# Will this change to a Trainium2 kernel pass its check?

The kernel runs 3 model parts in a row (pythia1b, helium, granmoe) on the 8 cores of one Trainium2 chip. It is written with Tile and Bass and kept as a source tree under src/, which a build step joins into one file. The check builds it, runs it in the instruction-level simulator with the race detector on, and compares the outputs with a reference. The source before the change passes.

## The change

~~~diff
--- a/src/common/kit.py
+++ b/src/common/kit.py
@@ -12,7 +12,7 @@
         self.banks = [Bank(b) for b in range(8)]
         self.section, self.seen = None, {}
         self.stream = Stream(self)
-        self.small = {name: Count(self, "small_" + name, step=16) for name in ("gains", "trig", "rest")}
+        self.small = {name: Count(self, "small_" + name, step=16) for name in ("gains", "trig", "biases", "rest")}
         self.loaded, self.ports = {}, {}
     def all_counts(self):
         return [*self.counts.values(), *self.stream.slots, *self.small.values()]
--- a/src/common/vectors.py
+++ b/src/common/vectors.py
@@ -13,13 +13,13 @@
     for n, name in enumerate(("cos", "sin")):
         k.small["trig"].mark(k.act.dma_start(out=k.a["trig_raw"][:, :, n, :], in_=k.ins["pythia1b_" + name].rearrange("(n p) e -> p n e", p=P)))
 def load_rest(k):
-    count, raw = k.small["rest"], k.a["bias_raw"]
+    biases, count, raw = k.small["biases"], k.small["rest"], k.a["bias_raw"]
     for name, column in (("b_q", B_Q), ("b_k", B_K)):
         v = k.ins["pythia1b_" + name].rearrange("(t p) -> p t", p=P)
-        yield count.mark(k.sp.dma_start(out=raw[:, column : column + 2], in_=v, allow_slow_non_contiguous=True))
+        yield biases.mark(k.sp.dma_start(out=raw[:, column : column + 2], in_=v, allow_slow_non_contiguous=True))
     for name, column, width in (("b_v", B_V, 2), ("b_up", B_UP, 8), ("b_o", B_O, 2), ("b_down", B_DOWN, 2)):
         v = k.ins["pythia1b_" + name].rearrange("(p j) -> p j", p=P)
-        yield count.mark(k.sp.dma_start(out=raw[:, column : column + width], in_=v))
+        yield biases.mark(k.sp.dma_start(out=raw[:, column : column + width], in_=v))
     for n, name in enumerate(("cos", "sin")):
         yield count.mark(k.sp.dma_start(out=k.a["g_trig"][:, n, :], in_=k.ins["granmoe_" + name].broadcast_to([P, 32])))
     rank = k.sp.partition_id()
@@ -44,7 +44,7 @@
     k.release(3, k.gains_made)
 def widen_biases(k):
     raw, wide = k.a["bias_raw"], k.a["bias"]
-    k.hold(k.pool, k.small["rest"].now())
+    k.hold(k.pool, k.small["biases"].now())
     k.settle("pool", k.pool.tensor_copy(wide[:, :B_OUT], raw[:, :B_OUT]))
     total = k.pool.tensor_tensor(wide[:, B_OUT:], wide[:, B_O:B_DOWN], wide[:, B_DOWN:B_OUT], ALU.add)
     k.biases_made = k.done("pool", total)
--- /dev/null
+++ b/src/common/warm.py
@@ -0,0 +1,5 @@
+from src.common.shapes import P
+def warm(k, count, bank=0):
+    for _ in range(count):
+        k.pe.matmul(k.a.f32(bank, P, P), k.a["ident"], k.a["ones"], start=True, stop=True)
+
--- a/src/granmoe/body.py
+++ b/src/granmoe/body.py
@@ -1,19 +1,25 @@
 from src.common.exchange import sent
 from src.common.fold import rows_from_tiles
+from src.common.warm import warm
 from src.granmoe import attend, finish, project
 from src.helium import finish as h_finish
+IDLE = 6
 def decode(k):
     k.act.preload_act_table_set("natural_log_exp_and_others")
     squared = project.inputs(k, 0)
+    warm(k, 7, IDLE)
     project.root(k, 1, squared)
     project.keep(k, 2, project.products(k, 2))
-    scored = attend.scores(k, 3)
-    powers = attend.softmax(k, 3, scored)
+    warm(k, 11, IDLE)
+    powers = attend.softmax(k, 3, attend.scores(k, 3))
     k.hold(k.dve, sent(k, "part_a"))
+    warm(k, 10, IDLE)
     folded = [h_finish.fold(k, 0, 4)]
     attend.sums(k, (1, 2), powers)
-    k.part_z = attend.output(k, 0, attend.mix(k, 7))
+    mixed = attend.mix(k, 7)
+    warm(k, 6, IDLE)
+    k.part_z = attend.output(k, 0, mixed)
     folded.append(h_finish.fold(k, 1, 5))
-    k.piece_h = rows_from_tiles(k, "own_h", "piece_h", 6, "dve", *folded)
+    k.piece_h = rows_from_tiles(k, "own_h", "piece_h", IDLE, "dve", *folded)
     finish.residual(k, 4)
 
--- a/src/pythia1b/prompt.py
+++ b/src/pythia1b/prompt.py
@@ -1,11 +1,8 @@
 from src.common import vectors
-from src.common.shapes import P
+from src.common.warm import warm
 from src.granmoe import prepare
 from src.pythia1b import attend, mlp, norm, project, rope, spread
 UP_BANKS = (6, 7, 0, 2, 3, 4, 7, 0)
-def warm(k, count, bank=0):
-    for _ in range(count):
-        k.pe.matmul(k.a.f32(bank, P, P), k.a["ident"], k.a["ones"], start=True, stop=True)
 def front(k):
     k.h_a_ready, k.h_m_ready, k.hid_ready, k.turned = [None] * 16, [None] * 16, {}, []
     vectors.widen_biases(k)
@@ -13,7 +10,7 @@
     warm(k, 44)
     norm.emit(k)
     vectors.spread_gains(k)
-    warm(k, 20)
+    warm(k, 52)
 def projections(k):
     filled = {}
     for n in spread.ROW_ORDER:
~~~

## Review

The change splits the small_rest count into small_biases and small_rest, moves warm into its own file, and adds dummy matmuls into bank 6 during the granmoe decode. This read asks how the small counts and the Bank objects are kept in src/common/kit.py.

~~~text
$ cat -n src/common/kit.py | sed -n '1,80p'
1	from concourse import mybir
2	from src.common.order import ENGINES, Bank, Count, Section, hold
3	from src.common.stream import Stream
4	ALU = mybir.AluOpType
5	ACT = mybir.ActivationFunctionType
6	class Kit:
7	    def __init__(self, tc, arena, ins, outs):
8	        self.tc, self.nc, self.a, self.ins, self.outs = tc, tc.nc, arena, ins, outs
9	        self.pe, self.act, self.dve = tc.nc.tensor, tc.nc.scalar, tc.nc.vector
10	        self.pool, self.sp = tc.nc.gpsimd, tc.nc.sync
11	        self.counts = {name: Count(self, "count_" + name) for name in ENGINES}
12	        self.banks = [Bank(b) for b in range(8)]
13	        self.section, self.seen = None, {}
14	        self.stream = Stream(self)
15	        self.small = {name: Count(self, "small_" + name, step=16) for name in ("gains", "trig", "rest")}
16	        self.loaded, self.ports = {}, {}
17	    def all_counts(self):
18	        return [*self.counts.values(), *self.stream.slots, *self.small.values()]
19	    def open(self, name, ends=("pe", "act", "dve")):
20	        return Section(self, name, ends)
21	    def hold(self, engine, *marks):
22	        hold(self, engine, marks)
23	    def done(self, engine, inst):
24	        return self.counts[engine].mark(inst)
25	    def settle(self, engine, inst):
26	        mark = self.done(engine, inst)
27	        self.hold(getattr(self, engine), mark)
28	        return mark
29	    def now(self, engine):
30	        return self.counts[engine].now()
31	    def bank(self, number):
32	        self.hold(self.pe, *self.banks[number].free)
33	        self.banks[number].free = ()
34	    def release(self, number, *marks):
35	        self.banks[number].free += marks
~~~

Kit holds eight Bank objects, and k.bank makes the tensor engine wait on the free marks of a bank, while warm makes no such call. This read asks what src/common/vectors.py loads under each small count and what waits on small_rest there.

~~~text
$ cat -n src/common/vectors.py | sed -n '1,70p'
1	from concourse import bass
2	from src.common.kit import ALU
3	from src.common.shapes import OWN, P
4	from src.pythia1b.plan import B_DOWN, B_K, B_O, B_OUT, B_Q, B_UP, B_V
5	def load_gains(k):
6	    count = k.small["gains"]
7	    for n, name in enumerate(("g_a", "b_a", "g_m", "b_m")):
8	        v = k.ins["pythia1b_" + name].rearrange("(r c) -> r c", c=1024)
9	        count.mark(k.act.dma_start(out=k.a["rows_ln"][2 * n : 2 * n + 2, :], in_=v))
10	    for row, name in ((0, "helium_g_m"), (8, "granmoe_g_a")):
11	        v = k.ins[name].rearrange("(r c) -> r c", c=OWN)
12	        count.mark(k.act.dma_start(out=k.a["rows_rms"][row : row + v.shape[0], :], in_=v))
13	    for n, name in enumerate(("cos", "sin")):
14	        k.small["trig"].mark(k.act.dma_start(out=k.a["trig_raw"][:, :, n, :], in_=k.ins["pythia1b_" + name].rearrange("(n p) e -> p n e", p=P)))
15	def load_rest(k):
16	    count, raw = k.small["rest"], k.a["bias_raw"]
17	    for name, column in (("b_q", B_Q), ("b_k", B_K)):
18	        v = k.ins["pythia1b_" + name].rearrange("(t p) -> p t", p=P)
19	        yield count.mark(k.sp.dma_start(out=raw[:, column : column + 2], in_=v, allow_slow_non_contiguous=True))
20	    for name, column, width in (("b_v", B_V, 2), ("b_up", B_UP, 8), ("b_o", B_O, 2), ("b_down", B_DOWN, 2)):
21	        v = k.ins["pythia1b_" + name].rearrange("(p j) -> p j", p=P)
22	        yield count.mark(k.sp.dma_start(out=raw[:, column : column + width], in_=v))
23	    for n, name in enumerate(("cos", "sin")):
24	        yield count.mark(k.sp.dma_start(out=k.a["g_trig"][:, n, :], in_=k.ins["granmoe_" + name].broadcast_to([P, 32])))
25	    rank = k.sp.partition_id()
26	    k.is_root = rank < 1
27	    own = k.ins["pythia1b_x"][:, bass.ds(rank * OWN, OWN)].rearrange("(n p) d -> p n d", p=96)
28	    yield count.mark(k.sp.dma_start(out=k.a["x_own"], in_=own))
29	def spread_gains(k):
30	    k.bank(3)
31	    k.hold(k.pe, k.small["gains"].now())
32	    out, column = k.a.bf16(3, P, 88), 0
33	    for name, rows, lanes in (("rows_ln", 8, 8), ("rows_rms", 12, 2)):
34	        source = k.a[name].rearrange("r (q j) -> r j q", j=lanes)
35	        for j in range(lanes):
36	            first = column + rows * j
37	            last = k.pe.transpose(out[:, first : first + rows], source[:, j, :], k.a["ident"][:rows, :rows])
38	        column += rows * lanes
39	    k.hold(k.act, k.done("pe", last))
40	    for first, width, lanes in ((0, 64, 8), (64, 24, 2)):
41	        sorted_in = k.a["gains"][:, first : first + width].rearrange("p (r j) -> p j r", j=lanes)
42	        last = k.act.copy(sorted_in, out[:, first : first + width].rearrange("p (j r) -> p j r", j=lanes))
43	    k.gains_made = k.done("act", last)
44	    k.release(3, k.gains_made)
45	def widen_biases(k):
46	    raw, wide = k.a["bias_raw"], k.a["bias"]
47	    k.hold(k.pool, k.small["rest"].now())
48	    k.settle("pool", k.pool.tensor_copy(wide[:, :B_OUT], raw[:, :B_OUT]))
49	    total = k.pool.tensor_tensor(wide[:, B_OUT:], wide[:, B_O:B_DOWN], wide[:, B_DOWN:B_OUT], ALU.add)
50	    k.biases_made = k.done("pool", total)
~~~

Kit keeps the small counts in one dictionary. This search asks where in src/ the small counts and the loader load_rest are used.

~~~text
$ grep -rnE 'small\[|small_|all_counts|alloc_semaphore|load_rest|semaphore|widen_biases|biases_made|gains_made' src
src/schedule.py:44:    small = vectors.load_rest(k)
src/common/kit.py:15:        self.small = {name: Count(self, "small_" + name, step=16) for name in ("gains", "trig", "rest")}
src/common/kit.py:17:    def all_counts(self):
src/common/order.py:9:        self.k, self.sem, self.step, self.value = k, k.tc.alloc_semaphore(name), step, 0
src/common/order.py:29:        for count in k.all_counts():
src/common/order.py:59:        for c in k.all_counts():
src/common/vectors.py:6:    count = k.small["gains"]
src/common/vectors.py:14:        k.small["trig"].mark(k.act.dma_start(out=k.a["trig_raw"][:, :, n, :], in_=k.ins["pythia1b_" + name].rearrange("(n p) e -> p n e", p=P)))
src/common/vectors.py:15:def load_rest(k):
src/common/vectors.py:16:    count, raw = k.small["rest"], k.a["bias_raw"]
src/common/vectors.py:31:    k.hold(k.pe, k.small["gains"].now())
src/common/vectors.py:43:    k.gains_made = k.done("act", last)
src/common/vectors.py:44:    k.release(3, k.gains_made)
src/common/vectors.py:45:def widen_biases(k):
src/common/vectors.py:47:    k.hold(k.pool, k.small["rest"].now())
src/common/vectors.py:50:    k.biases_made = k.done("pool", total)
src/common/exchange.py:8:        self.arrived, self.sent = (k.tc.alloc_semaphore(f"{kind}_{name}") for kind in ("arrived", "sent"))
src/pythia1b/spread.py:19:    k.hold(k.dve, filled, k.gains_made)
src/pythia1b/project.py:26:    k.hold(k.act, k.q_filled, k.biases_made)
src/pythia1b/project.py:27:    k.hold(k.dve, k.k_filled, k.biases_made)
src/pythia1b/rope.py:6:    k.hold(k.pe, k.small["trig"].now())
src/pythia1b/prompt.py:11:    vectors.widen_biases(k)
src/pythia1b/finish.py:8:    k.hold(k.pe, k.small["rest"].now())
src/granmoe/prepare.py:61:    k.hold(k.dve, k.gains_made, k.small["rest"].now(), k.loaded["g_wq"], k.loaded["g_wk"], k.loaded["g_wv"])
~~~

Those lines show small_rest is waited for in widen_biases on Pool, in pythia1b/finish.py line 8 on pe and in granmoe/prepare.py line 61 on dve; load_rest is a generator, and schedule.py line 44 creates it. Hazards named so far: a reader of g_trig or x_own that leant on the Pool wait, a mark taken too early, and warm writing a live bank 6. This read asks when load_rest is advanced.

~~~text
$ cat -n src/schedule.py | sed -n '1,80p'
1	from src.common import consts, exchange, store, vectors
2	from src.common.exchange import arrival
3	from src.common.fold import rows_from_tiles
4	from src.granmoe import body as g_body
5	from src.granmoe import finish as g_finish
6	from src.granmoe import load as g_load
7	from src.granmoe import prepare, project
8	from src.helium import body as h_body
9	from src.helium import load as h_load
10	from src.pythia1b import finish, load, prompt, second
11	def run(k):
12	    with k.open("constants", ends=("pool",)):
13	        consts.emit(k)
14	        prepare.constants(k)
15	    with k.open("stack") as section:
16	        layer_one(k)
17	        layer_two(k)
18	        layer_three(k)
19	        section.finish("w_o w_down", k.down_a_done)
20	        section.finish("x w_v w_q w_k h_a h_m", k.up_done)
21	        section.finish("w_gate", k.gate_up_done)
22	        store.rows_landed(k, section, "rows_b", "rows_b", exchange.sent(k, "part_h1"))
23	        section.finish("rows_a", k.piece_a[1])
24	    store.prompt_rows(k, 1, "rows_b")
25	    with k.open("rows") as section:
26	        store.rows_landed(k, section, "rows_a", "rows_a")
27	    store.prompt_rows(k, 0, "rows_a")
28	    with k.open("final"):
29	        g_finish.fold(k, 1)
30	        exchange.all_sent(k)
31	    store.decoded(k)
32	    for n in range(2):
33	        with k.open(f"last{n}") as section:
34	            store.rows_landed(k, section, f"rows_h{n}", f"rows_h{n}")
35	        store.helium_rows(k, n)
36	def layer_one(k):
37	    x = load.prompt(k)
38	    k.stream.load(k.act, *x[1])
39	    k.stream.feed([x[0], x[2]])
40	    vectors.load_gains(k)
41	    projections = load.projections(k)
42	    k.stream.feed(projections[:1], k.loaded["x0"])
43	    k.stream.feed(projections[1:2], k.loaded["x1"])
44	    small = vectors.load_rest(k)
45	    for big in projections[2:] + load.up(k):
46	        k.stream.feed([big])
47	        next(small, None)
48	    list(small)
49	    k.stream.feed(load.out(k) + g_load.projections(k) + g_load.past(k, "k_past", "k_past"))
50	    prompt.front(k)
51	    prompt.projections(k)
52	    up = h_load.up_low(k) + h_load.up_high(k)
53	    k.stream.feed(h_load.gate(k) + up[:1], k.k_filled)
54	    prompt.attention_and_up(k)
55	    k.hold(k.pool, k.softmax_done)
56	    project.clear(k)
57	    prompt.down_second_half(k)
58	    exchange.scatter_parts(k, "part_b", "send_b", "recv_b", *k.parts_b)
59	    second.turn_keys(k)
60	    exchange.signal(k, "turned", k.keys_read)
61	    k.stream.feed(up[1:2], arrival(k, "part_b"), exchange.sent(k, "part_b"))
62	    prepare.repeat_keys(k)
63	    k.folded_b = finish.fold(k, 1, "b", 4)
64	    exchange.gather(k, "y", exchange.flat(k.a["own_b"]), k.a["recv_y"], k.folded_b, arrival(k, "turned"))
65	    second.up_first_half(k)
66	    k.stream.feed(up[2:] + h_load.down(k), arrival(k, "y"), exchange.sent(k, "y"), k.up_done)
67	    second.down_first_half(k)
68	    exchange.scatter_parts(k, "part_a", "send_a", "recv_a", *k.parts_a)
69	    k.stream.feed(g_load.past(k, "v_past", "v_stage") + g_load.output(k), arrival(k, "part_a"), exchange.sent(k, "part_a"))
70	def layer_two(k):
71	    h_body.gate_and_up(k)
72	    exchange.to_root(k, [exchange.rows_job(k, "rows_b", "piece_b", "rows_b", k.piece_b[1], arrival(k, "part_a"))])
73	    exchange.signal(k, "gated", k.gate_up_done)
74	    h_body.down_first(k)
75	    exchange.gather(k, "x", k.a["send_x"], k.a["recv_x"], k.shared, k.parts_cleared)
76	    h_body.down_lane(k, 0)
77	    exchange.scatter_lane(k, "part_h0", "send_h", 0, "recv_h0", *k.parts_h, arrival(k, "gated"))
78	    k.values_made = [prepare.sort_values(k, engine, lane) for engine, lane in (("dve", 0), ("dve", 1), ("act", 2))]
79	    h_body.down_lane(k, 1)
80	    k.values_made.append(prepare.sort_values(k, "act", 3))
~~~

The lines show that list(small) in schedule.py line 48 drains load_rest before prompt.front runs, so both marks are complete when taken. An open hazard is a reader of g_trig that leant on the Pool wait. This read asks which engine reads g_trig in granmoe/prepare.py and what it waited for.

~~~text
$ cat -n src/granmoe/prepare.py | sed -n '1,80p'
1	from src.common.consts import diagonal
2	from src.common.kit import ALU
3	from src.common.shapes import P
4	from src.granmoe.config import COLUMNS, HEAD, LANES, NEW, PAST, ROWS, SEQS, TILES
5	from src.pythia1b.plan import GAIN_G
6	GROUP = 3
7	def constants(k):
8	    parity, pick = k.a["parity"], k.a["pick_new"]
9	    k.settle("pool", k.pool.memset(parity, 0.0))
10	    k.settle("pool", k.pool.memset(parity[0:64, :, 0, :], 1.0))
11	    k.settle("pool", k.pool.memset(parity[64:128, :, 1, :], 1.0))
12	    k.settle("pool", k.pool.memset(pick, 0.0))
13	    k.settle("pool", diagonal(k, pick, NEW, 1.0, step=0))
14	def transpose_keys(k, group, bank):
15	    k.bank(bank)
16	    k.hold(k.pe, k.loaded["k_past"])
17	    out = k.a.bf16(bank, P, GROUP, LANES, ROWS)
18	    for g in range(GROUP):
19	        for lane in range(LANES):
20	            for parity in range(2):
21	                b = 2 * (group * GROUP + g) + parity
22	                keys = k.a["k_past"][:, b, HEAD * lane : HEAD * (lane + 1)]
23	                half = out[HEAD * parity : HEAD * (parity + 1), g, lane, :]
24	                last = k.pe.transpose(half, keys, k.a["ident"][:ROWS, :ROWS])
25	    k.keys_read = k.done("pe", last)
26	    return k.keys_read
27	def keep_keys(k, group, bank, transposed):
28	    k.hold(k.dve, transposed)
29	    pairs = k.a["keys_t"][:, group * GROUP : (group + 1) * GROUP, :PAST]
30	    k.keys_made = k.done("dve", k.dve.tensor_copy(pairs, k.a.bf16(bank, P, GROUP, PAST)))
31	    k.release(bank, k.keys_made)
32	def repeat_keys(k):
33	    k.hold(k.pool, k.keys_made)
34	    k.keys_repeated = k.done("pool", k.pool.tensor_copy(k.a["keys_t"][:, :, PAST:], k.a["keys_t"][:, :, : COLUMNS - PAST]))
35	def clear_parts(k):
36	    k.parts_cleared = k.done("dve", k.dve.memset(k.a["recv_z"], 0.0))
37	def clear_new_value(k):
38	    k.value_cleared = k.settle("dve", k.dve.memset(k.a["v_past"][64 : NEW + 1, LANES - 1, :], 0.0))
39	def sort_values(k, engine, lane):
40	    on, copy = (k.dve, k.dve.tensor_copy) if engine == "dve" else (k.act, k.act.copy)
41	    k.hold(on, k.loaded["v_stage"], k.value_cleared)
42	    source = k.a["v_stage"].rearrange("p b (l e) -> p l b e", l=LANES)[:, lane]
43	    return k.done(engine, copy(k.a["v_past"][:ROWS, lane].rearrange("p (b e) -> p b e", b=SEQS), source))
44	def _turned(k, w, out):
45	    by_cos, by_sin = (k.a["f_tmp"][:, n, :].rearrange("p (d h e) -> p d h e", d=TILES, h=2) for n in range(2))
46	    k.hold(k.dve, k.now("dve"))
47	    for n, product in enumerate((by_cos, by_sin)):
48	        trig = k.a["g_trig"][:, n, :].unsqueeze(1).unsqueeze(1).broadcast_to([P, TILES, 2, 32])
49	        yield k.done("dve", k.dve.tensor_tensor(product, w.rearrange("p d (h e) -> p d h e", h=2), trig, ALU.mult))
50	    c, s = by_cos, by_sin
51	    k.hold(k.dve, k.now("dve"))
52	    yield k.done("dve", k.dve.tensor_tensor(c[:, :, 0, :], c[:, :, 0, :], s[:, :, 1, :], ALU.subtract))
53	    yield k.done("dve", k.dve.tensor_tensor(c[:, :, 1, :], c[:, :, 1, :], s[:, :, 0, :], ALU.add))
54	    k.hold(k.dve, k.now("dve"))
55	    yield from _gained(k, k.a["f_tmp"][:, 0, :].rearrange("p (d m) -> p d m", d=TILES), out)
56	def _gained(k, w, out):
57	    gain = k.a["gains"][:, GAIN_G : GAIN_G + TILES].unsqueeze(2).broadcast_to([P, TILES, HEAD])
58	    for copy in range(2):
59	        yield k.done("dve", k.dve.tensor_tensor(out[:, :, copy * HEAD : (copy + 1) * HEAD], w, gain, ALU.mult))
60	def fold_weights(k):
61	    k.hold(k.dve, k.gains_made, k.small["rest"].now(), k.loaded["g_wq"], k.loaded["g_wk"], k.loaded["g_wv"])
62	    for g in range(2):
63	        yield from _turned(k, k.a["g_wq"][:, :, g * HEAD : (g + 1) * HEAD], k.a["f_q"][:, :, g, :])
64	    yield from _turned(k, k.a["g_wk"], k.a["f_k"])
65	    yield from _gained(k, k.a["g_wv"], k.a["f_v"])
~~~

x_own is filled in load_rest too, and the search showed pe waiting on small_rest at pythia1b/finish.py line 8. This read asks whether that wait covers the read of x_own in both the first and later folds.

~~~text
$ cat -n src/pythia1b/finish.py | sed -n '1,50p'
1	from concourse import mybir
2	from src.common.exchange import arrival
3	from src.common.kit import ALU
4	from src.common.shapes import HALF, P
5	from src.pythia1b.plan import B_OUT
6	def residual(k, half, bank):
7	    k.bank(bank)
8	    k.hold(k.pe, k.small["rest"].now())
9	    out = k.a.f32(bank, P, 2, HALF)
10	    for j in range(2):
11	        for n in range(2):
12	            x = k.a["x_own"][:, 2 * half + n, :].rearrange("p (q j) -> p j q", j=2)[:, j, :]
13	            tokens = out[:, j, n * 96 : (n + 1) * 96]
14	            last = k.pe.matmul(tokens, x, k.a["ident"][:96, :96], start=j == n == 0, stop=j == n == 1, skip_group_check=True)
15	    return k.done("pe", last)
16	def fold(k, half, name, bank):
17	    opened = residual(k, half, bank)
18	    k.hold(k.dve, arrival(k, "part_" + name))
19	    return [_fold_lane(k, j, "recv_" + name, "own_" + name, bank, opened) for j in range(2)][-1]
20	def _fold_lane(k, j, recv, own, bank, opened):
21	    parts = k.a[recv][:, :, j * HALF : (j + 1) * HALF].rearrange("p r t -> p t r")
22	    tmp, bias = k.a["fold_tmp"], k.a["bias"][:, B_OUT + j : B_OUT + j + 1]
23	    k.hold(k.dve, k.now("dve"))
24	    k.settle("dve", k.dve.tensor_reduce(tmp, parts, axis=mybir.AxisListType.X, op=ALU.add))
25	    k.hold(k.dve, opened)
26	    out = k.a.f32(bank, P, 2, HALF)[:, j, :]
27	    mark = k.done("dve", k.dve.scalar_tensor_tensor(k.a[own][:, j, :], out, bias, tmp, ALU.add, ALU.add))
28	    if j == 1:
29	        k.release(bank, mark)
30	    return mark
~~~

schedule.py showed layer_two starting with h_body.gate_and_up, with the two down_lane calls after it. This read asks which calls follow and where decode starts, so the last owner of bank 6 can be found.

~~~text
$ cat -n src/schedule.py | sed -n '70,120p'
70	def layer_two(k):
71	    h_body.gate_and_up(k)
72	    exchange.to_root(k, [exchange.rows_job(k, "rows_b", "piece_b", "rows_b", k.piece_b[1], arrival(k, "part_a"))])
73	    exchange.signal(k, "gated", k.gate_up_done)
74	    h_body.down_first(k)
75	    exchange.gather(k, "x", k.a["send_x"], k.a["recv_x"], k.shared, k.parts_cleared)
76	    h_body.down_lane(k, 0)
77	    exchange.scatter_lane(k, "part_h0", "send_h", 0, "recv_h0", *k.parts_h, arrival(k, "gated"))
78	    k.values_made = [prepare.sort_values(k, engine, lane) for engine, lane in (("dve", 0), ("dve", 1), ("act", 2))]
79	    h_body.down_lane(k, 1)
80	    k.values_made.append(prepare.sort_values(k, "act", 3))
81	    exchange.scatter_lane(k, "part_h1", "send_h", 1, "recv_h1", *k.parts_h)
82	    k.piece_a = rows_from_tiles(k, "own_a", "piece_a", 3, "act", k.folded_a)
83	    exchange.to_root(k, [exchange.rows_job(k, "rows_a", "piece_a", "rows_a", k.piece_a[1])])
84	def layer_three(k):
85	    g_body.decode(k)
86	    z = ("z", [(lambda rank: k.a["recv_z"][:, rank, :], k.a["g_part"])], (k.part_z,))
87	    rows = [exchange.half_rows_job(k, f"rows_h{n}", "piece_h", n, f"rows_h{n}", k.piece_h[n]) for n in range(2)]
88	    exchange.to_root(k, [z, *rows])
~~~

layer_two drives the helium products through h_body, which is src/helium/body.py. This read asks which bank numbers helium/body.py passes for the gate, up and down products.

~~~text
$ cat -n src/helium/body.py | sed -n '1,60p'
1	from src.common.exchange import arrival, sent
2	from src.common.fold import rows_from_tiles
3	from src.granmoe import prepare
4	from src.helium import down, gate_up, norm
5	from src.pythia1b import finish
6	def gate_and_up(k):
7	    k.joined, k.squared = [None] * 7, [None, None]
8	    k.hold(k.act, arrival(k, "y"), sent(k, "part_b"))
9	    k.h_in_ready += [norm.scale_input(k, d) for d in range(len(k.h_in_ready), 16)]
10	    for half in range(2):
11	        norm.squares(k, half)
12	    k.act.preload_act_table_set("natural_log_exp_and_others")
13	    for f in range(7):
14	        banks = (2 * (f % 2), 2 * (f % 2) + 1)
15	        gated, upped = gate_up.product(k, "w_gate", f, banks[0]), gate_up.product(k, "h_up", f, banks[1])
16	        if f == 0:
17	            norm.root(k, 3)
18	            k.act.preload_act_table_set("silu_and_others")
19	        gate_up.join(k, f, banks, gated, upped)
20	        if f == 1:
21	            k.piece_b = rows_from_tiles(k, "own_b", "piece_b", 6, "dve", k.folded_b)
22	            prepare.clear_new_value(k)
23	    k.gate_up_done = k.now("pe")
24	def down_first(k):
25	    prepare.clear_parts(k)
26	    k.hold(k.act, sent(k, "part_b"))
27	    for d in (0, 1):
28	        down.product(k, d, 4 + d, range(6))
29	    for d in range(8):
30	        down.keep_part(k, d, 4 + d % 4, down.product(k, d, 4 + d % 4, range(6, 7) if d < 2 else range(7)), "act")
31	    k.folded_a = finish.fold(k, 0, "a", 3)
32	def down_lane(k, lane):
33	    k.hold(k.dve, sent(k, "part_b"))
34	    for n, d in enumerate(range(8 + lane, 16, 2)):
35	        down.keep_part(k, d, 4 + n % 4, down.product(k, d, 4 + n % 4, range(7)), "dve" if n % 2 else "act")
36	    k.parts_h = (k.now("act"), k.now("dve"))
~~~

In down_lane, helium/body.py passes bank 4 + n % 4 to product and keep_part in down.py, and an engine name to keep_part. This read asks which engine reads the PSUM view in keep_part and when its mark is taken.

~~~text
$ cat -n src/helium/down.py | sed -n '1,40p'
1	from src.common.shapes import HALF, P
2	from src.helium.config import HID_TILES, tile_rows
3	FIRST = 168
4	def product(k, d, bank, hidden):
5	    i, j = divmod(d, 2)
6	    if hidden[0] == 0:
7	        k.bank(bank)
8	    out = k.a.f32(bank, P, HALF)
9	    for f in hidden:
10	        k.hold(k.pe, k.loaded[f"h_down{f // 3}"], k.joined[f])
11	        rows = tile_rows(f)
12	        cols = k.a["h_down"][:rows, f, :].rearrange("p (i q j) -> p i j q", i=8, j=2)[:, i, j, :]
13	        last = k.pe.matmul(out, cols, k.a["h_hid"][:rows, f, :], start=f == 0, stop=f == HID_TILES - 1)
14	    return k.done("pe", last)
15	def keep_part(k, d, bank, filled, name):
16	    engine, copy = (k.dve, k.dve.tensor_copy) if name == "dve" else (k.act, k.act.copy)
17	    out = k.a.f32(bank, P, HALF)
18	    k.hold(engine, filled)
19	    if d < 8:
20	        k.shared = k.done(name, copy(k.a["send_x"][:, 24 * d : 24 * d + 24], out[:, FIRST:]))
21	    kept = k.done(name, copy(k.a["send_h"][:, d, :], out))
22	    k.release(bank, kept)
23	    return kept
~~~

The diff puts the first idle matmuls between project.inputs and project.root. This read asks for the waits on pe in inputs, root, products and keep, ahead of and between the new idle matmuls.

~~~text
$ cat -n src/granmoe/project.py | sed -n '1,60p'
1	from src.common.exchange import arrival
2	from src.common.kit import ALU
3	from src.common.norms import inverse_root
4	from src.common.shapes import CORES, P
5	from src.granmoe.config import PAIRS, PAST, SEQS, TILES, WIDTH
6	def by_group(ap):
7	    return ap.rearrange("p g (r a) -> p r a g", a=2)
8	def clear(k):
9	    k.pool.memset(k.a["g_x"], 0.0)
10	    k.cleared = k.settle("pool", k.pool.memset(k.a["g_mix"], 0.0))
11	def inputs(k, bank):
12	    k.bank(bank)
13	    out = k.a.f32(bank, P, TILES * SEQS)
14	    tiles = k.a["recv_y"].rearrange("p i (j t) -> p i j t", j=2)[:, 0:4, :, 168:192]
15	    k.pe.matmul(out.rearrange("p (i j t) -> p i j t", i=4, j=2), k.a["ident"], tiles, start=True, stop=False)
16	    k.hold(k.pe, arrival(k, "x"))
17	    for r in range(CORES):
18	        last = k.pe.matmul(out, k.a["ident"], k.a["recv_x"][:, r, :], start=False, stop=r == CORES - 1)
19	    x = k.a["g_x"][:, :, :SEQS]
20	    k.hold(k.dve, k.done("pe", last), k.cleared)
21	    k.x_ready = k.done("dve", k.dve.tensor_copy(x, out.rearrange("p (d t) -> p d t", t=SEQS)))
22	    k.release(bank, k.x_ready)
23	    k.hold(k.dve, k.x_ready)
24	    return k.done("dve", k.dve.tensor_tensor(k.a["g_sq"], x, x, ALU.mult))
25	def root(k, bank, squared):
26	    k.bank(bank)
27	    k.hold(k.pe, squared)
28	    out = k.a.f32(bank, P, SEQS)
29	    for d in range(TILES):
30	        last = k.pe.matmul(out, k.a["ones"], k.a["g_sq"][:, d, :], start=d == 0, stop=d == TILES - 1)
31	    k.hold(k.act, k.done("pe", last))
32	    rooted = inverse_root(k, k.a["g_root"], out, WIDTH, k.a["eps"])
33	    k.release(bank, rooted)
34	    k.hold(k.dve, rooted)
35	    root = k.a["g_root"].rearrange("p (r a) -> p r a", a=2).unsqueeze(3).broadcast_to([P, PAIRS, 2, 2])
36	    k.settle("dve", k.dve.tensor_tensor(k.a["g_mask"], k.a["parity"], root, ALU.mult))
37	def products(k, bank):
38	    k.bank(bank)
39	    k.hold(k.pe, k.x_ready)
40	    out = k.a.f32(bank, P, 4, SEQS)
41	    for slot, w in enumerate((k.a["f_q"][:, :, 0, :], k.a["f_q"][:, :, 1, :], k.a["f_k"], k.a["f_v"])):
42	        for d in range(TILES):
43	            last = k.pe.matmul(out[:, slot, :], w[:, d, :], k.a["g_x"][:, d, :SEQS], start=d == 0, stop=d == TILES - 1)
44	    return k.done("pe", last)
45	def keep(k, bank, projected):
46	    out, mask = k.a.f32(bank, P, 4, SEQS), k.a["g_mask"]
47	    k.hold(k.dve, projected)
48	    k.q_ready = k.done("dve", k.dve.tensor_tensor(k.a["g_q"], by_group(out[:, 0:2, :]), mask, ALU.mult))
49	    k.hold(k.dve, k.keys_repeated)
50	    key = out[:, 2, :].rearrange("p (r a) -> p r a", a=2)
51	    k.settle("dve", k.dve.tensor_tensor(k.a["g_ktmp"], key, mask[:, :, :, 0], ALU.mult))
52	    k.key_ready = k.done("dve", k.dve.tensor_tensor(k.a["keys_t"][:, :, PAST], k.a["g_ktmp"][:, :, 0], k.a["g_ktmp"][:, :, 1], ALU.add))
53	    k.release(bank, k.done("dve", k.dve.tensor_tensor(k.a["g_v"], out[:, 3, :], k.a["g_root"], ALU.mult)))
~~~

helium/down.py and body.py show bank 6 last filled for d=13 and copied by act, with release. Hazard to close: the first seven idle matmuls write bank 6 with no k.bank(6). This read asks whether rows_from_tiles, run between, makes pe wait on a later act mark.

~~~text
$ cat -n src/common/fold.py | sed -n '1,40p'
1	from src.common.shapes import CORES, P
2	def add_parts(k, out, recv):
3	    for r in range(CORES):
4	        last = k.pe.matmul(out, k.a["ident"], recv[:, r, :], start=False, stop=r == CORES - 1, skip_group_check=True)
5	    return k.done("pe", last)
6	def rows_from_tiles(k, own, piece, bank, engine, *ready):
7	    k.bank(bank)
8	    k.hold(k.pe, *ready)
9	    out = k.a.bf16(bank, 96, 2, 2, P)
10	    for n in range(2):
11	        for j in range(2):
12	            last = k.pe.transpose(out[:, n, j, :], k.a[own][:, j, n * 96 : (n + 1) * 96], k.a["ident"])
13	    on, copy = (k.dve, k.dve.tensor_copy) if engine == "dve" else (k.act, k.act.copy)
14	    k.hold(on, k.done("pe", last))
15	    copied = [k.done(engine, copy(k.a[piece][:, n, :].rearrange("p (q j) -> p j q", j=2), out[:, n, :, :])) for n in range(2)]
16	    k.release(bank, copied[1])
17	    return copied
~~~

granmoe/project.py shows inputs takes bank 0 and waits on its free marks, and line 16 makes pe wait for the arrival of exchange x before the idle matmuls. This read asks, in helium/gate_up.py, which engine released banks 0 and 1 last, and so what that wait covers.

~~~text
$ cat -n src/helium/gate_up.py | sed -n '1,45p'
1	from src.common.kit import ACT, ALU
2	from src.common.shapes import HALF, TILES, by_tile
3	from src.helium.config import tile_rows
4	def tile_of(k, name, d):
5	    block = d // 2
6	    if name == "w_gate":
7	        return by_tile(k.a[name])[:, d, :], k.loaded[f"w_gate{block // 2}"]
8	    if block < 5:
9	        return by_tile(k.a["h_up_lo"])[:, d, :], k.loaded[f"h_up_lo{int(block > 1)}"]
10	    return by_tile(k.a["h_up_hi"])[:, d - 10, :], k.loaded["h_up_hi0"]
11	def product(k, name, f, bank):
12	    rows = tile_rows(f)
13	    k.bank(bank)
14	    out = k.a.f32(bank, rows, HALF)
15	    for d in range(TILES):
16	        w, loaded = tile_of(k, name, d)
17	        k.hold(k.pe, k.h_in_ready[d], loaded)
18	        last = k.pe.matmul(out, w[:, 128 * f : 128 * f + rows], k.a["h_in"][:, d, :], start=d == 0, stop=d == TILES - 1)
19	    return k.done("pe", last)
20	def join(k, f, banks, gated, upped):
21	    rows, slot = tile_rows(f), f % 2
22	    tmp, root = k.a[f"h_tmp{slot}"][:rows], k.a["h_root"][:rows]
23	    k.hold(k.dve, gated, k.root_ready, k.joined[f - 2] if f > 1 else None)
24	    scaled = k.done("dve", k.dve.tensor_tensor(tmp[:, 0, :], k.a.f32(banks[0], rows, HALF), root, ALU.mult))
25	    k.release(banks[0], scaled)
26	    k.hold(k.act, scaled)
27	    silu = k.done("act", k.act.activation(tmp[:, 0, :], tmp[:, 0, :], ACT.Silu))
28	    k.hold(k.dve, upped)
29	    scaled = k.done("dve", k.dve.tensor_tensor(tmp[:, 1, :], k.a.f32(banks[1], rows, HALF), root, ALU.mult))
30	    k.release(banks[1], scaled)
31	    k.hold(k.dve, silu, scaled)
32	    k.joined[f] = k.done("dve", k.dve.tensor_tensor(k.a["h_hid"][:rows, f, :], tmp[:, 0, :], tmp[:, 1, :], ALU.mult))
~~~

granmoe/project.py lines 16, 27 and 39 are the k.hold calls on pe in its steps, beside the k.bank calls for banks 0, 1 and 2, and none of them names the act copy of d=13. The question left is how the changed kernel runs.

## Verdict

1. The change splits bias loads from small_rest, moves warm, adds idle matmuls on bank 6 in decode and lengthens the bank 0 warm-up.
2. Split: schedule.py line 48 drains load_rest before prompt.front, so both marks are final. x_own is read by pe after the wait in pythia1b/finish.py line 8, g_trig by dve after prepare.py line 61, and bias_raw by Pool after the new biases wait. Closed.
3. Bank 6, the weightiest: down_lane(1) fills bank 6 with d=13 (n=2, bank 4+2), and keep_part copies it on act and releases the bank (helium/down.py lines 15 to 22). Before, the next bank 6 user was rows_from_tiles in decode, which calls k.bank(6). warm calls no k.bank.
4. Between d=13 and warm(k, 7, IDLE), the holds on pe name bank 7's dve release (d=14), h_down's loads, joined, folded_a (dve), bank 3's release, bank 0's dve release and arrival x. Exchange x is sent before down_lane (schedule.py lines 75 to 79). None covers act's d=13 copy; x_ready and squared are waited for later.
5. So pe's write and act's read of bank 6 are unordered: a data race.

Forecast: data race.

## The check

~~~text
tile_stack_pythia1b_helium_granmoe.py: 42 modules, 1444 lines
E   concourse.bass_interp.WorkerRaceCondition: Worker process crashed during simulation: 1 (exit code 1), 2 (exit code 1), 3 (exit code 1), 4 (exit code 1), 5 (exit code 1), 6 (exit code 1), 7 (exit code 1), 8 (exit code 1)
E   Worker 1 raised bass_rust.PsumBankConflict: PSUM bank conflict (core 0): PE WRITE(bank6) and the earlier Activation READ(bank6) both use PSUM bank 6, partitions 0-31, and nothing orders them: the earlier instruction is Activation instruction #110 and engine PE is only synchronized with Activation instructions through #107. Two engines may not access one 2048-byte PSUM bank within the same 32-partition quadrant at the same time, reads included and whether or not their bytes overlap (here partitions 0-127 on Activation and 0-127 on PE): the bank is one single-ported RAM per partition and the hardware does not arbitrate. On trn2 the NEFF runs to completion and NRT reports TRAINIUM_NC_ERROR_TYPE_PSUM_COLLISION (NRT_EXEC_COMPLETED_WITH_ERR, code 1004), a colliding read can return corrupted data and a colliding Activation or DVE write is mostly dropped; measured for every pairing of a PE write, an Activation read or write and a DVE read or write in one block, clean across quadrants and across banks. Order the two with a semaphore wait, or put them on different banks. (neuron-cc's sched
E   Prior Instruction I-3094 : ACT TensorCopy wait:S[count_pe]>=126 out=[dt.bfloat16@timed_kernel/send_h_2925_set+2496:[[3072, 128], [1, 192]]] in=[dt.float32@bank6_set:[[512, 128], [1, 192]]]  update:S[count_act]++1 layer=timed_kernel
E   Current Instruction I-3826 :  PE Matmult out=[dt.float32@bank6_set:[[512, 128], [1, 128]]] in=[dt.bfloat16@timed_kernel/ones_107_set:[[128, 128], [1, 128]], dt.bfloat16@timed_kernel/ident_97_set:[[128, 128], [1, 128]]] start_tensor_calc=True stop_tensor_calc=True tile_size=(128, 128) tile_position=(0, 0)  layer=timed_kernel
E   Prior READ AP: PhysicalAccessPattern(ap=[[512, 128], [1, 192]], offset=0, dtype=dt.float32, dynamic_ap_info=None, memref='bank6', memsetref='bank6_set', shape_register=None, bass_ap=None)
E   Current WRITE AP: PhysicalAccessPattern(ap=[[512, 128], [1, 128]], offset=0, dtype=dt.float32, dynamic_ap_info=None, memref='bank6', memsetref='bank6_set', shape_register=None, bass_ap=None)
E   Prior Instruction Traceback:
E     File "test_sim_stack_pythia1b_helium_granmoe.py", line 1161, in test_tile_stack_pythia1b_helium_granmoe
E       _rtest()
E     File "test_sim_stack_pythia1b_helium_granmoe.py", line 867, in test_tile_stack_pythia1b_helium_granmoe
E       _ret = tile_stack_pythia1b_helium_granmoe_kernel(tc, ins, outs)
E     File "src/main.py:23, in tile_stack_pythia1b_helium_granmoe_kernel
E       schedule__run(k)
E     File "src/schedule.py:17, in schedule__run
E       schedule__layer_two(k)
E     File "src/schedule.py:79, in schedule__layer_two
E       helium_body__down_lane(k, 1)
E     File "src/helium/body.py:35, in helium_body__down_lane
E       helium_down__keep_part(k, d, 4 + n % 4, helium_down__product(k, d, 4 + n % 4, range(7)), "dve" if n % 2 else "act")
E     File "src/helium/down.py:21, in helium_down__keep_part
E       kept = k.done(name, copy(k.a["send_h"][:, d, :], out))
E   Current Instruction Traceback:
E     File "test_sim_stack_pythia1b_helium_granmoe.py", line 1161, in test_tile_stack_pythia1b_helium_granmoe
E       _rtest()
E     File "test_sim_stack_pythia1b_helium_granmoe.py", line 867, in test_tile_stack_pythia1b_helium_granmoe
E       _ret = tile_stack_pythia1b_helium_granmoe_kernel(tc, ins, outs)
E     File "src/main.py:23, in tile_stack_pythia1b_helium_granmoe_kernel
E       schedule__run(k)
E     File "src/schedule.py:18, in schedule__run
E       schedule__layer_three(k)
E     File "src/schedule.py:85, in schedule__layer_three
E       granmoe_body__decode(k)
E     File "src/granmoe/body.py:10, in granmoe_body__decode
E       common_warm__warm(k, 7, granmoe_body__IDLE)
E     File "src/common/warm.py:4, in common_warm__warm
E       k.pe.matmul(k.a.f32(bank, common_shapes__P, common_shapes__P), k.a["ident"], k.a["ones"], start=True, stop=True)
E   (The other workers' errors are in this exception's `raised`, and on stderr.)
1 failed
~~~

## Finding the cause

The run answered PsumBankConflict: pe writes bank 6 from warm(k, 7, IDLE) in granmoe/body.py line 10 while act's copy of the same bank in helium/down.py line 21, Activation instruction #110, is unordered with it, and pe was synchronized with Activation only through #107. The question is whether taking bank 6 with k.bank before the first idle matmul cures it and leaves no second conflict.

The message names a pe write of bank 6 by the idle matmul at src/granmoe/body.py line 10 and an earlier act read of bank 6, instruction 110, by keep_part at src/helium/down.py line 21, called from helium_body down_lane(k, 1). In that lane n=2 puts d=13 in bank 4+2=6 and on act, and keep_part leaves its mark in the bank's free list. The change's warm(k, 7, IDLE) writes bank 6 without k.bank, so pe waits for no such mark; it has seen act only through instruction 107. In the old code the bank's next user in decode was rows_from_tiles, which does call k.bank(6). The added line takes the mark before the first idle matmul, after the matmuls of inputs have been queued.

~~~diff
--- a/src/granmoe/body.py
+++ b/src/granmoe/body.py
@@ -7,6 +7,7 @@
 def decode(k):
     k.act.preload_act_table_set("natural_log_exp_and_others")
     squared = project.inputs(k, 0)
+    k.bank(IDLE)
     warm(k, 7, IDLE)
     project.root(k, 1, squared)
     project.keep(k, 2, project.products(k, 2))
~~~

The check likely passes: pe waits for act's copy of d=13 before it writes bank 6, and the later idle matmuls follow on pe in order. That act copy needs a matmul already ahead on pe, so no deadlock is likely.

~~~text
tile_stack_pythia1b_helium_granmoe.py: 42 modules, 1445 lines
Relative error of output 0 in the simulator: 4.123e-03
Relative error of output 1 in the simulator: 4.886e-03
Relative error of output 2 in the simulator: 4.886e-03
1 passed
~~~

## Why

In src/helium/body.py, down_lane(k, 1) puts d=13 in PSUM bank 6; keep_part in src/helium/down.py copies it out on act and leaves the copy's mark with k.release. The change's warm(k, 7, IDLE) in src/granmoe/body.py then writes bank 6 on pe without k.bank. The check raised PsumBankConflict: that copy was Activation instruction #110, and pe was synchronized with Activation only through #107. With just k.bank(IDLE) added before that warm call, the check passed, so the two runs isolate the missing wait.

In these runs pe's first decode write to bank 6 failed where no k.bank call for that bank stood ahead of it in decode, and held where one did: inside rows_from_tiles before the change, before the first idle matmul in the version that passed.

Read before the verdict: src/common/kit.py:1-80, src/common/vectors.py:1-70, src/schedule.py:1-80, src/granmoe/prepare.py:1-80, src/pythia1b/finish.py:1-50, src/schedule.py:70-120, src/helium/body.py:1-60, src/helium/down.py:1-40, src/granmoe/project.py:1-60, src/common/fold.py:1-40, src/helium/gate_up.py:1-45.
